# Will this change to a Trainium2 kernel pass its check?

The kernel runs 3 model parts in a row (f5, fnetb, gmlpl) on the 8 cores of one Trainium2 chip. It is written with Tile and Bass and kept as a source tree under src/, which a build step joins into one file. The check builds it, runs it in the instruction-level simulator with the race detector on, and compares the outputs with a reference. The source before the change passes.

## The change

~~~diff
--- a/src/f5/front.py
+++ b/src/f5/front.py
@@ -8,15 +8,18 @@
     out = arena.bank(0, modulate.NEAR, at=SPARE)
     s.wait(nc.tensor, modulate.silu_cond(nc, s, b, consts, arena.bank16(1, 1, at=2 * SPARE)))
     mark = modulate.product(nc, s, b, b.w_near, modulate.NEAR, out)
+    first = FirstNorm(nc, arena, s, b, consts)
+    first.stats_by_act(1)
+    s.keep(b.x.all()[1], b.junk[:, :], b.mv6[:, :, :], b.nbias6[:, :, :], by="act")
     modulate.rows(nc, s, consts, b.near_part, arena.bank(1, 128, rows=modulate.NEAR, at=SPARE), b.near_rows, modulate.copy(nc, s, out, b.near_part, mark))
     s.keep(b.w_near[:, :], b.silu16[:, :], b.cond[:, :], by="pe act")
     s.keep(b.half[:, :], b.silu[:, :], b.near_rows[:, :], by="act")
     s.keep(b.near_part[:, :], *arena.banks(0), by="pe act")
-def run(nc, arena, s, b, consts, early):
+    return first
+def run(nc, arena, s, b, consts, early, first):
     turned = early.transpose(nc, s, arena.bank16(0, early.n, at=2 * SPARE + 32), consts)
-    first = FirstNorm(nc, arena, s, b, consts)
+    first.s, first.squares = s, None
     first.stats(0)
-    first.stats_by_act(1)
     early.copy(nc, s, turned)
     first.stats(2)
     first.scale_by_act(0)
--- a/src/f5/loads.py
+++ b/src/f5/loads.py
@@ -7,10 +7,10 @@
     w_mod = ins["f5_w_mod"]
     part = lambda dst, first, n: [(dst[:, m * D : (m + 1) * D], w_mod[:, (first + m) * D : (first + m + 1) * D]) for m in range(n)]
     stream.load([(b.cond[:, :], ins["f5_cond"])], nc.scalar)
+    stream.load([x[0]])
+    stream.load([x[1]], nc.scalar)
     stream.together(part(b.w_near, 0, 2))
     stream.load(consts.early(nc), nc.scalar)
-    stream.load([x[0]])
-    stream.load([x[1]], nc.scalar)
     stream.load([x[2]])
     stream.together([early.load(name, ins["f5_" + name]) for name in ("b_mod", "b_q", "b_k", "b_v")], nc.scalar)
     stream.load(x[3:])
--- a/src/f5/stages.py
+++ b/src/f5/stages.py
@@ -11,10 +11,10 @@
     me = nc.sync.partition_id()
     with open_to(tc, b.near[:, :, :]) as cc:
         with sections.open("near", "pe act dve pool") as s:
-            front.near(nc, arena, s, b, consts)
+            first = front.near(nc, arena, s, b, consts)
         gather_halves(cc, b.near, b.near_rows[:, :])
         with sections.open("front", "pe act dve pool") as s:
-            front.run(nc, arena, s, b, consts, early)
+            front.run(nc, arena, s, b, consts, early, first)
         with sections.open("consts", "pool") as s:
             consts.fill_rest(nc, s)
     with open_to(tc, b.mixR[:, :, :], b.far[:, :, :], sems=2) as cc:
~~~

## Review

The change moves FirstNorm's construction and stats_by_act(1) from the section named front into the section named near, and moves two x loads earlier. Which files make up src, so that the definitions of sections, FirstNorm and loads can be located?

~~~text
$ wc -l src/*
    1 src/NAME
  206 src/build.py
   33 src/common/arena.py
   26 src/common/columns.py
   48 src/common/consts.py
   69 src/common/exchange.py
   25 src/common/norm.py
   28 src/common/pieces.py
   43 src/common/section.py
   37 src/common/stream.py
   21 src/common/warm.py
  129 src/f5/attention.py
    9 src/f5/config.py
   32 src/f5/ffn.py
   49 src/f5/front.py
   48 src/f5/ln1.py
   27 src/f5/loads.py
   51 src/f5/modulate.py
   32 src/f5/norm2.py
   31 src/f5/oproj.py
   38 src/f5/plan.py
   98 src/f5/project.py
   34 src/f5/rope.py
   55 src/f5/stages.py
   18 src/f5/tail.py
    7 src/fnetb/config.py
   29 src/fnetb/ffn.py
   22 src/fnetb/layer.py
   11 src/fnetb/loads.py
   28 src/fnetb/mix.py
   27 src/fnetb/norm1.py
   30 src/fnetb/norm2.py
   17 src/fnetb/partial.py
   27 src/fnetb/plan.py
   67 src/fnetb/stages.py
   15 src/fnetb/tables.py
   19 src/fnetb/vectors.py
    7 src/gmlpl/config.py
   51 src/gmlpl/gate.py
   19 src/gmlpl/loads.py
   19 src/gmlpl/norm.py
   17 src/gmlpl/plan.py
   52 src/gmlpl/project.py
   44 src/gmlpl/stages.py
   22 src/gmlpl/tables.py
   20 src/gmlpl/total.py
   16 src/main.py
    9 src/outputs.py
   39 src/schedule.py
 1802 total
~~~

The listing showed src/f5/ln1.py and src/common/section.py among the files that likely hold FirstNorm and the section object. What does src/f5/ln1.py do in FirstNorm's constructor and in stats_by_act, and which engine and tiles does each line use?

~~~text
$ cat -n src/f5/ln1.py | sed -n '1,48p'
1	from src.common.norm import ACTF, ALU, Norm
2	from src.f5.config import D, EPS, KD, KT
3	class FirstNorm:
4	    def __init__(self, nc, arena, s, b, consts):
5	        self.nc, self.arena, self.s, self.b, self.consts = nc, arena, s, b, consts
6	        self.known, self.ready, self.shift, self.squares = [None] * KT, [None] * KT, [None] * KT, None
7	    def stats(self, a):
8	        nc, s, b = self.nc, self.s, self.b
9	        norm = Norm(nc, s, EPS, b.stats6[:, a, :, :], b.mv6[:, a, :], b.rstd6[:, a, :], self.consts.minus_half[:, :])
10	        for j in range(2):
11	            norm.part(j, b.x[a][:, j * 512 : (j + 1) * 512])
12	        norm.finish()
13	        self.known[a], self.shift[a] = norm.ready, (b.mv6[:, a, 0:1], ALU.subtract)
14	    def stats_by_act(self, a):
15	        nc, s, b = self.nc, self.s, self.b
16	        total, minus = b.mv6[:, a, 0:1], b.nbias6[:, a, :]
17	        s.wait(nc.scalar, self.squares)
18	        s.wait(nc.scalar, s.up("act", nc.scalar.activation(b.junk[:, :], b.x[a], ACTF.Identity, accum_out=total)))
19	        s.wait(nc.scalar, s.up("act", nc.scalar.activation(minus, total, ACTF.Identity, scale=-1.0 / D)))
20	        self.squares = s.up("act", nc.scalar.activation(b.junk[:, :], b.x[a], ACTF.Square, bias=minus, accum_out=b.mv6[:, a, 1:2]))
21	        self.shift[a] = (minus, ALU.add)
22	    def finish(self, a):
23	        nc, s, b = self.nc, self.s, self.b
24	        var = b.mv6[:, a, 1:2]
25	        s.wait(nc.vector, self.squares)
26	        s.wait(nc.gpsimd, s.up("dve", nc.vector.tensor_scalar(var, var, 1.0 / D, EPS, ALU.mult, ALU.add)))
27	        self.known[a] = s.up("pool", nc.gpsimd.tensor_tensor(b.rstd6[:, a, :], var, self.consts.minus_half[:, :], ALU.pow))
28	    def scale(self, a):
29	        nc, s, b, (shift, op) = self.nc, self.s, self.b, self.shift[a]
30	        s.wait(nc.vector, self.known[a])
31	        self.ready[a] = s.up("dve", nc.vector.tensor_scalar(b.x[a], b.x[a], shift, b.rstd6[:, a, :], op, ALU.mult))
32	    def scale_by_act(self, a):
33	        nc, s, b = self.nc, self.s, self.b
34	        bias = b.nbias6[:, a, :]
35	        s.wait(nc.vector, self.known[a])
36	        s.wait(nc.scalar, s.up("dve", nc.vector.tensor_scalar(bias, self.shift[a][0], -1.0, b.rstd6[:, a, :], ALU.mult, ALU.mult)))
37	        self.ready[a] = s.up("act", nc.scalar.activation(b.x[a], b.x[a], ACTF.Identity, bias=bias, scale=b.rstd6[:, a, :]))
38	    def turn(self, a, busy={}):
39	        nc, s, b = self.nc, self.s, self.b
40	        s.wait(nc.tensor, self.ready[a])
41	        for k in sorted(range(KD), key=lambda k: k in busy):
42	            s.wait(nc.tensor, busy.get(k))
43	            out = self.arena.bank16(k, 128, at=a * 128)
44	            last = nc.tensor.transpose(out, b.x[a][:, k * 128 : (k + 1) * 128], self.consts.eye)
45	        return s.up("pe", last)
46	    def keep(self):
47	        b = self.b
48	        self.s.keep(*b.x.all(), b.junk[:, :], b.stats6[:, :, :, :], b.mv6[:, :, :], b.rstd6[:, :, :], b.nbias6[:, :, :], self.consts.minus_half[:, :], by="pe act dve pool")
~~~

What do open, keep and wait do in src/common/section.py, and what orders one section against the next?

~~~text
$ cat -n src/common/section.py | sed -n '1,43p'
1	from contextlib import contextmanager
2	LINES = ("pe", "act", "dve", "pool", "dma")
3	class Section:
4	    def __init__(self, sems):
5	        self.sems, self.count, self.done, self.kept = sems, dict.fromkeys(sems, 0), {}, []
6	    def up(self, line, ins, *final):
7	        step = 16 if line == "dma" else 1
8	        self.count[line] += step
9	        ins.then_inc(self.sems[line], step)
10	        mark = (self.sems[line], self.count[line])
11	        if final:
12	            self.done.setdefault(mark, []).extend(final)
13	        return mark
14	    def wait(self, engine, *marks):
15	        for mark in marks:
16	            if mark is not None:
17	                engine.wait_ge(*mark)
18	    def at(self, mark, *tensors):
19	        self.done.setdefault(mark, []).extend(tensors)
20	    def keep(self, *tensors, by):
21	        self.kept.append((tensors, by))
22	    def close(self):
23	        for line, n in self.count.items():
24	            if n:
25	                self.done.setdefault((self.sems[line], n), [])
26	        for tensors, by in self.kept:
27	            for line in by.split():
28	                if self.count[line]:
29	                    self.done[(self.sems[line], self.count[line])].extend(tensors)
30	class Sections:
31	    def __init__(self, tc):
32	        self.tc, self.turn = tc, dict.fromkeys(LINES, 0)
33	        self.sems = {line: [tc.alloc_semaphore(f"{line}_{i}") for i in range(2)] for line in LINES}
34	    @contextmanager
35	    def open(self, name, lines):
36	        sems = {}
37	        for line in lines.split():
38	            sems[line] = self.sems[line][self.turn[line] % 2]
39	            self.turn[line] += 1
40	        s = Section(sems)
41	        with self.tc.tile_critical(name=name, done=s.done):
42	            yield s
43	            s.close()
~~~

The listing showed src/f5/front.py with 49 lines. What is the full order of calls in near and run before the change, and what else does src/f5/front.py do with squares and s?

~~~text
$ cat -n src/f5/front.py | sed -n '1,49p'
1	from src.common.warm import warm
2	from src.f5 import modulate, rope
3	from src.f5.config import WARM_FIRST, WARM_TURN
4	from src.f5.ln1 import FirstNorm
5	SPARE = 384
6	def near(nc, arena, s, b, consts):
7	    consts.fill(nc, s)
8	    out = arena.bank(0, modulate.NEAR, at=SPARE)
9	    s.wait(nc.tensor, modulate.silu_cond(nc, s, b, consts, arena.bank16(1, 1, at=2 * SPARE)))
10	    mark = modulate.product(nc, s, b, b.w_near, modulate.NEAR, out)
11	    modulate.rows(nc, s, consts, b.near_part, arena.bank(1, 128, rows=modulate.NEAR, at=SPARE), b.near_rows, modulate.copy(nc, s, out, b.near_part, mark))
12	    s.keep(b.w_near[:, :], b.silu16[:, :], b.cond[:, :], by="pe act")
13	    s.keep(b.half[:, :], b.silu[:, :], b.near_rows[:, :], by="act")
14	    s.keep(b.near_part[:, :], *arena.banks(0), by="pe act")
15	def run(nc, arena, s, b, consts, early):
16	    turned = early.transpose(nc, s, arena.bank16(0, early.n, at=2 * SPARE + 32), consts)
17	    first = FirstNorm(nc, arena, s, b, consts)
18	    first.stats(0)
19	    first.stats_by_act(1)
20	    early.copy(nc, s, turned)
21	    first.stats(2)
22	    first.scale_by_act(0)
23	    first.stats(3)
24	    first.finish(1)
25	    first.stats_by_act(4)
26	    first.stats(5)
27	    first.scale_by_act(2)
28	    first.scale(1)
29	    first.scale(3)
30	    first.finish(4)
31	    spread = rope.spread(nc, s, b)
32	    added = modulate.add_one(nc, s, early)
33	    first.scale(5)
34	    first.scale(4)
35	    s.wait(nc.tensor, early.ready)
36	    warm(nc, arena, consts, 0, WARM_FIRST, cols=128, at=SPARE)
37	    for a, n in ((0, WARM_TURN), (1, 2), (3, 2), (5, 2), (2, 0)):
38	        first.turn(a)
39	        if n:
40	            warm(nc, arena, consts, 0, n, cols=128, at=SPARE)
41	    s.wait(nc.vector, added)
42	    mod = modulate.total(nc, s, b, consts, arena.bank(1, modulate.NEAR, at=SPARE), b.near, 0, early.col("b_mod", 0, modulate.NEAR))
43	    last = first.turn(4, {1: mod})
44	    s.at(last, *arena.banks(0))
45	    rope.turn(nc, arena, s, b, consts, spread)
46	    first.keep()
47	    s.at(mod, b.mod[:, :])
48	    s.keep(b.near[:, :, :], consts.raw[:, :], consts.all[:, :], *arena.banks(*range(2, 8)), by="pe")
49	    s.keep(early.rows[:, :], early.cols[:, :], by="pe act dve pool")
~~~

src/f5/ln1.py showed that stats_by_act runs on nc.scalar over x, junk, mv6 and nbias6; section.py passes kept tensors into tile_critical's done; front.py calls finish(1) at line 24 before stats_by_act(4). Hazards: overlapping memory of junk, mv6, nbias6 or x with tiles live in the near section; a lost wait on squares, reset to None. Where does src/f5/plan.py place junk, mv6, nbias6, x, w_near and the near tiles?

~~~text
$ cat -n src/f5/plan.py | sed -n '1,38p'
1	from src.common.arena import BF16, F32, Region
2	from src.common.pieces import Cols, Rows
3	from src.f5.config import D, E, FF, KD, KF, KT, OWN, T
4	class Buffers:
5	    def __init__(self, arena, zones):
6	        def lay(region, **tensors):
7	            for name, (shape, dtype) in tensors.items():
8	                setattr(self, name, arena.place("f5_" + name, region.take(shape, dtype), shape, dtype))
9	        def rest(region):
10	            return Region(region.next, region.end - region.next)
11	        region = Region(*zones["ffn"])
12	        self.w_up = Cols(arena, region, "f5_w_up", [128, KD, FF], 4)
13	        self.w_down = Rows(arena, region, "f5_w_down", [128, KF, D], 4)
14	        self.w_o = Rows(arena, Region(*zones["proj"]), "f5_w_o", [128, KD, D], 2)
15	        front = Region(*zones["front"])
16	        lay(front, wq=([128, KD, 128], BF16), wk=([128, KD, 128], BF16), wv=([128, KD, 128], BF16), hT=([128, KD, T], BF16))
17	        region = rest(front)
18	        self.x = Rows(arena, region, "f5_x", [128, KT, D], KT)
19	        lay(region, w_near=([128, 2 * D], BF16), w_far=([128, 4 * D], BF16))
20	        lay(rest(front), qcos=([128, T], BF16), kcos=([128, T], BF16), qsin=([128, T], BF16), ksin=([128, T], BF16),
21	            q0=([128, T], BF16), q1=([128, T], BF16), k0=([128, T], BF16), k1=([128, T], BF16),
22	            v=([128, KT, 2, E + 1], BF16), pT=([128, 2, KT, T // 2], BF16),
23	            mix=([128, KT, 128], BF16), mixT=([128, T], BF16), mixR=([128, KD, OWN], BF16))
24	        lay(rest(front), hidT=([128, KF, OWN], BF16), y_a=([OWN, 384], BF16), y_b=([OWN, 384], BF16), y_rest=([OWN, 256], BF16))
25	        self.y = (self.y_a, self.y_b)
26	        lay(Region(*zones["front"]), rows=([128, 2 * D], BF16), x1=([OWN, D], F32), xn1=([OWN, D], BF16), h2T=([128, KD, OWN], BF16))
27	        lay(Region(zones["f5"][0], 12 * 1024), y0=([128, KT, D], BF16))
28	        lay(Region(zones["proj"][0] + 12 * 1024, 4 * 1024), y_all=([OWN, D], BF16))
29	        lay(Region(zones["front"][0] + 42 * 1024, 2048), junk=([128, D], BF16))
30	        lay(Region(zones["front"][0] + 47 * 1024, 2048), near=([128, 1, 128], F32), far=([128, 2, 128], F32),
31	            stats6=([128, KT, 2, 6], F32), mv6=([128, KT, 2], F32), rstd6=([128, KT, 1], F32), nbias6=([128, KT, 1], F32))
32	        lay(Region(zones["fnet"][0] + 4096, 3072), cos2=([128, KT, 128], BF16), sin2=([128, KT, 128], BF16))
33	        lay(Region(zones["f5"][0] + 6 * 1024, 1024), near_rows=([16, 128], F32), far_rows=([32, 128], F32))
34	        lay(Region(*zones["f5"]), cs=([128, 2, KT, 32], BF16), cosT=([128, T], BF16), sinT=([128, T], BF16), near_part=([128, 16], F32), far_part=([128, 32], F32), cond=([1, 128], BF16), half=([128, 1], F32),
35	            x_own=([OWN, D], BF16), gates=([OWN, 2, D], F32),
36	            nbias=([128, 3, 1], F32), mod=([128, 48], F32), modT=([48, 128], F32),
37	            silu=([128, 1], F32), silu16=([128, 1], BF16), stats=([128, 3, 2, 6], F32), mv=([128, 3, 2], F32),
38	            rstd=([128, 3, 1], F32), negmax16=([128, 2 * KT], BF16), rsum=([128, 3, 1], F32))
~~~

The load order change lies in src/f5/loads.py, which uses a stream object. How does src/common/stream.py split loads over queues, and does its order carry any wait or slot limit?

~~~text
$ cat -n src/common/stream.py | sed -n '1,37p'
1	RING = 8
2	class Stream:
3	    def __init__(self, tc):
4	        self.tc, self.n = tc, 0
5	        self.ring = [tc.alloc_semaphore(f"load_{i}") for i in range(RING)]
6	        self.pace, self.steps = tc.alloc_semaphore("pace"), 0
7	        self.sent, self.sends = tc.alloc_semaphore("sent"), 0
8	    def load(self, loads, queue=None):
9	        queue = queue or self.tc.nc.sync
10	        for dst, src in loads:
11	            sem = self.ring[self.n % RING]
12	            with self.tc.tile_critical(name=f"load_{self.n}", done={(sem, 16): [dst.tensor.ap()]}):
13	                queue.dma_start(out=dst, in_=src).then_inc(sem, 16)
14	            self.n += 1
15	    def together(self, loads, queue=None):
16	        sem = self.ring[self.n % RING]
17	        whole = {dst.tensor.name: dst.tensor.ap() for dst, _ in loads}
18	        with self.tc.tile_critical(name=f"load_{self.n}", done={(sem, 16 * len(loads)): list(whole.values())}):
19	            for dst, src in loads:
20	                (queue or self.tc.nc.sync).dma_start(out=dst, in_=src).then_inc(sem, 16)
21	        self.n += 1
22	    def step(self, engine):
23	        engine.nop().then_inc(self.pace, 1)
24	        self.steps += 1
25	    def behind_sends(self, sections, consts):
26	        self.sends += 1
27	        with sections.open("sent", "pool") as s:
28	            s.up("pool", self.tc.nc.gpsimd.memset(consts.minus_half[:, :], -0.5))
29	            self.tc.nc.gpsimd.nop().then_inc(self.sent, 1)
30	            s.keep(consts.minus_half[:, :], by="pool")
31	        with self.tc.tile_critical(name=f"behind_{self.sends}", done={}):
32	            self.tc.nc.sync.wait_ge(self.sent, self.sends)
33	    def hold(self, ahead=1):
34	        with self.tc.tile_critical(name=f"hold_{self.steps + ahead}", done={}):
35	            self.tc.nc.sync.wait_ge(self.pace, self.steps + ahead)
36	def chunks(w):
37	    return w.rearrange("(k p) n -> p k n", p=128)
~~~

The loads file is changed by the diff in the order of x[0], x[1], w_near and consts.early. What is the whole of src/f5/loads.py, including the lines that define x?

~~~text
$ cat -n src/f5/loads.py | sed -n '1,27p'
1	from concourse import bass
2	from src.common.stream import chunks
3	from src.f5.config import BLOCK, D
4	def first_loads(nc, stream, b, early, cols, consts, ins):
5	    rows = [256 * (2 - a // 2) + 128 * (a % 2) for a in range(6)]
6	    x = [(dst, chunks(ins["f5_x"][first : first + 128, :])) for first, dst in zip(rows, b.x.all())]
7	    w_mod = ins["f5_w_mod"]
8	    part = lambda dst, first, n: [(dst[:, m * D : (m + 1) * D], w_mod[:, (first + m) * D : (first + m + 1) * D]) for m in range(n)]
9	    stream.load([(b.cond[:, :], ins["f5_cond"])], nc.scalar)
10	    stream.together(part(b.w_near, 0, 2))
11	    stream.load(consts.early(nc), nc.scalar)
12	    stream.load([x[0]])
13	    stream.load([x[1]], nc.scalar)
14	    stream.load([x[2]])
15	    stream.together([early.load(name, ins["f5_" + name]) for name in ("b_mod", "b_q", "b_k", "b_v")], nc.scalar)
16	    stream.load(x[3:])
17	    stream.together([(b.cs[:, i, :, :], chunks(ins["f5_" + n])) for i, n in enumerate(("cos", "sin"))])
18	    stream.load([(dst[:, :, :], chunks(ins["f5_w_" + n])) for n, dst in (("k", b.wk), ("q", b.wq))])
19	    stream.load(consts.next())
20	    stream.together(part(b.w_far, 2, 4))
21	    stream.load([(b.wv[:, :, :], chunks(ins["f5_w_v"]))])
22	    names = [(f"{v}_a{i}", f"fnetb_{v}_a{i}") for i in (0, 1) for v in "gb"] + [("g_g", "gmlpl_g_a0"), ("g_b", "gmlpl_b_a0")]
23	    names += [("b_up", "f5_b_up"), ("b_up0", "fnetb_b_m0up"), ("b_up1", "fnetb_b_m1up")]
24	    stream.together([cols.load(name, ins[src]) for name, src in names])
25	    stream.load(consts.late(nc))
26	def own_rows(b, ins, me):
27	    return [(b.x_own[BLOCK * i : BLOCK * (i + 1), :], ins["f5_x"][bass.ds(me * BLOCK + 256 * (2 - i), BLOCK), :]) for i in range(3)]
~~~

stream.py reuses eight ring semaphores, with done value 16 in load and 16 times the number of loads in together; the diff moves x[0] from load_3 to load_1, so load_9, x[5], now shares x[0]'s semaphore. How is a second load on one ring semaphore ordered after the waits of the first? Which lines of the docs describe tile_critical, done marks and reuse of a semaphore?

~~~text
$ grep -rnE 'tile_critical|done=|reuse|clear' docs
(library or docs, not printed)
~~~

The grep pointed to docs/trainium-docs/programming-models/02-tile.md lines 118 to 161. What does the page say of entry waits, shared semaphores, and what waits for a listed tile?

~~~text
$ cat -n docs/trainium-docs/programming-models/02-tile.md | sed -n '112,185p'
(library or docs, not printed)
~~~

The page showed that a listed semaphore keeps counting across sections and that a later increment waits for the earlier section's count, so load_9 waits for the arrival of x[0], not for its readers; the ring reuse is not blocked by readers. The page also showed that, with done=, Tile holds back an instruction in a body until what was done before to the tensors it accesses is finished. The size terms KT, D, KD, E, T and OWN in src/f5/plan.py come from src/f5/config.py. Which values do they have, so that the byte ranges of x, w_near, w_far and junk can be worked out?

~~~text
$ cat -n src/f5/config.py | sed -n '1,9p'
1	T, D, FF, HEADS, E = 768, 1024, 2048, 16, 64
2	CORES = 8
3	OWN, BLOCK, BLOCKS = 96, 32, 3
4	KD, KF, KT = D // 128, FF // 128, T // 128
5	EPS = 1e-6
6	SCALE = 0.125
7	PER_CORE = D // CORES
8	WARM_FIRST, WARM_TURN, WARM_MIX, WARM_NORM, WARM_TOKENS = 16, 24, 8, 8, 10
9	WARM_STEP = 3
~~~

Sizes are known: x, w_near and w_far end at junk's first byte. Junk's same-engine order rests on the page's general rule for earlier work on a body's tensors. Does the check confirm that the changed kernel passes?

## Verdict

1. The change moves stats_by_act(1) into near and loads x[0], x[1] earlier.
2. Lost squares wait: finish(1) waited on squares (ln1.py 25); now it is None. Carrying the old mark across would be wrong, since Tile counts from section entry. The new keep lists x[1], junk, mv6, nbias6 at near's final act count (section.py 26-29), after Square. By the Tile page, finish(1) reading mv6 and scale(1) reading nbias6 and writing x[1] wait for it. Closed.
3. Junk: stats_by_act(4) overwrites it without its squares wait, on the same engine. The page's rule for earlier work on a listed tensor likely gives the wait; this is the weightiest risk, and it is open.
4. Memory: in the front zone x starts at 18 KiB (three 2 KiB weights plus 12 KiB hT); 12 KiB x, 4 KiB w_near, 8 KiB w_far end at 42 KiB, where junk starts. mv6 and nbias6 follow near, far and stats6. Closed for the first loads.
5. Ring: x[5] is load_9 and shares load_1's semaphore, now x[0]'s. A later increment waits for the earlier count, not for readers. Closed.
6. Likely outcome: passes.

Forecast: passes.

## The check

~~~text
tile_stack_f5_fnetb_gmlpl.py: 47 modules, 1647 lines
Relative error of output 0 in the simulator: 2.421e-03
Relative error of output 1 in the simulator: 4.587e-03
Relative error of output 2 in the simulator: 6.136e-03
1 passed
~~~

## What the pass rests on

The check printed 1 passed, so the changed kernel stands. The reset to None beside first.s in front.py bears on counts: near's mark belongs to another section. For a body that waits on a semaphore listed only by an earlier section, which library lines tell whether the entry count is added?

~~~text
$ grep -rnE 'count at entry|entry count|at entry|listed semaphore|sem_base|critical_section_records|done_sems|lists? (the|a|this) semaphore' lib/concourse
(library or docs, not printed)
~~~

Ordering by gather_halves turns on whether the broadcast runs on Pool and waits there for near_rows, which would order front's Pool work behind near's last Activation instruction. Which lines in the collective source name the engine of the broadcast?

~~~text
$ grep -rnE 'def remote_dma_broadcast_einops|def remote_dma_broadcast|gpsimd\.remote_dma|gpsimd\.trigger|def wait_inc' lib/concourse
(library or docs, not printed)
~~~

The greps did not show whether the entry count is added; tile.py line 989 showed that the broadcast's trigger is issued on gpsimd, likely behind near_rows, so near's keep may be doubly covered. Does removing the reset of squares, and nothing else, make the check fail?

The reset of squares in front.run keeps near's mark out of the next section. In near, Activation counts three in silu_cond, three in stats_by_act, one in copy and one in rows, so Square's mark is 6 and the entry count of the next section is 8. Without the reset, finish(1) likely waits on near's Activation semaphore for 8 plus 6, while front counts on the other one of the pair. Vector should then stand for ever, and the run should end in a deadlock.

~~~diff
--- a/src/f5/front.py
+++ b/src/f5/front.py
@@ -18,7 +18,7 @@
     return first
 def run(nc, arena, s, b, consts, early, first):
     turned = early.transpose(nc, s, arena.bank16(0, early.n, at=2 * SPARE + 32), consts)
-    first.s, first.squares = s, None
+    first.s = s
     first.stats(0)
     early.copy(nc, s, turned)
     first.stats(2)
~~~

Deadlock: Vector in finish(1) likely waits for 14 on near's Activation semaphore, which front does not increment; the build or the simulator should stop and likely name that semaphore.

~~~text
tile_stack_f5_fnetb_gmlpl.py: 47 modules, 1647 lines
Relative error of output 0 in the simulator: 2.421e-03
Relative error of output 1 in the simulator: 4.587e-03
Relative error of output 2 in the simulator: 6.136e-03
1 passed
~~~

The check printed 1 passed without the reset, so the forecast deadlock did not come and the reset is not what the result rests on; the entry count was likely not added for a semaphore that front does not list. Does leaving first.s bound to near's closed section make the check fail?

Rebinding first.s gives FirstNorm the semaphores and counts of the open section. Without it, FirstNorm's marks in front go on from near's counts. near raises pe three times (silu_cond, product, rows), and six turn calls then give the mark 9. front.run lists that mark for banks 0 with s.at, though front's body adds 6 to that semaphore. By the Tile page the compile stops where Tile is able to count that a body's increments do not make up its largest listed value, so the build should refuse the kernel.

~~~diff
--- a/src/f5/front.py
+++ b/src/f5/front.py
@@ -18,7 +18,7 @@
     return first
 def run(nc, arena, s, b, consts, early, first):
     turned = early.transpose(nc, s, arena.bank16(0, early.n, at=2 * SPARE + 32), consts)
-    first.s, first.squares = s, None
+    first.squares = None
     first.stats(0)
     early.copy(nc, s, turned)
     first.stats(2)
~~~

Refused: the build likely stops because front lists 9 on near's pe semaphore while its body adds 6; the message likely concerns the listed value of that semaphore.

~~~text
tile_stack_f5_fnetb_gmlpl.py: 47 modules, 1647 lines
E   AssertionError: tile_critical(done=...) (traced at src/common/section.py:41): the body adds 6 to Sem101 (pe_0), but done= lists 9
1 failed
~~~

## Why

In src/f5/front.py, near builds FirstNorm on near's Section and runs stats_by_act(1) there; run then sets first.s to front's Section, so the mark of the last turn call, which run lists for banks 0, comes from front's counts. Without that rebinding the build stopped: the body added 6 to pe_0, while done= listed 9. The new keep lists x[1], junk, mv6 and nbias6 at near's last act count, after Square; no run removed it, so the runs do not isolate what orders front's accesses behind near's.

The first try, like step 2 of the verdict, slipped in holding that near's squares mark could not be carried into front: without the reset the check passed.

In these runs, the build held where front listed marks from its own counts and failed where it listed one continued from near's.

Read before the verdict: src/f5/ln1.py:1-48, src/common/section.py:1-43, src/f5/front.py:1-49, src/f5/plan.py:1-38, src/common/stream.py:1-37, src/f5/loads.py:1-27, docs/trainium-docs/programming-models/02-tile.md:112-185, src/f5/config.py:1-9.
